# Will this change to a Trainium2 kernel pass its check?

The kernel runs 3 model parts in a row (gemma270, modernb, openelm) on the 8 cores of one Trainium2 chip. It is written with Tile and Bass and kept as a source tree under src/, which a build step joins into one file. The check builds it, runs it in the instruction-level simulator with the race detector on, and compares the outputs with a reference. The source before the change passes.

## The change

~~~diff
--- a/src/common/stream.py
+++ b/src/common/stream.py
@@ -1,8 +1,15 @@
 from src.common.arena import BF16
-RING = 12
+RING, PIECE, WINDOW = 32, 5 * 1024, 3
+class Load:
+    def __init__(self, tensor, dst, src, span):
+        self.tensor, self.dst, self.src, self.span = tensor, dst, src, span
+    def pieces(self):
+        count = self.dst.shape[1]
+        step = max(1, PIECE * count // (self.span.stop - self.span.start))
+        return [slice(i, min(i + step, count)) for i in range(0, count, step)]
 class Stream:
     def __init__(self, k):
-        self.k, self.shelf, self.loads, self.sent, self.live = k, k.arena.shelf["ring"], [], 0, {}
+        self.k, self.shelf, self.loads, self.sent, self.piece, self.live = k, k.arena.shelf["ring"], [], 0, 0, {}
         self.sems = [k.tc.alloc_semaphore(f"stream{i}") for i in range(RING)]
     def plan(self, name, shape, src, rows=None, view=None):
         size = 2
@@ -12,24 +19,38 @@
             self.shelf.reopen()
         first = self.shelf.at
         tensor = self.shelf.put(name, shape, BF16)
-        self.loads.append((tensor, view(tensor[:]) if view else tensor[:rows], src, range(first, self.shelf.at)))
+        self.loads.append(Load(tensor, view(tensor[:]) if view else tensor[:rows], src, range(first, self.shelf.at)))
         return tensor
-    def send(self, most=None):
-        k = self.k
-        while self.sent < len(self.loads) and most != 0:
-            tensor, dst, src, span = self.loads[self.sent]
-            if any(span.start < other.stop and other.start < span.stop for other in self.live.values()):
+    def ready(self, most):
+        out = []
+        for load in self.loads[self.sent : self.sent + (most or len(self.loads))]:
+            if any(load.span.start < other.stop and other.start < load.span.stop for other in self.live.values()):
                 break
-            sem = self.sems[self.sent % RING]
-            with k.tc.tile_critical(name=f"stream{self.sent}", done={(sem, 16): [tensor[:]]}):
-                k.nc.sync.dma_start(dst, src).then_inc(sem, 16)
-            self.live[tensor.name] = span
-            self.sent += 1
-            most = most and most - 1
-    def free(self, *tensors):
+            self.live[load.tensor.name] = load.span
+            out.append(load)
+        return out
+    def send(self, most=None, behind=()):
+        nc, loads, table, under_way = self.k.nc, self.ready(most), {}, []
+        if not loads:
+            return
+        with self.k.tc.tile_critical(name=f"stream{self.sent}", done=table):
+            if behind:
+                nc.sync.keepalive_nop([nc.sync.lower_ap(t[:]) for t in behind])
+            for load in loads:
+                for piece in load.pieces():
+                    if len(under_way) >= WINDOW:
+                        nc.sync.wait_ge(*under_way[-WINDOW])
+                    sem = self.sems[self.piece % RING]
+                    under_way.append((sem, 16 * sum(sem is other for other, _ in under_way) + 16))
+                    nc.sync.dma_start(load.dst[:, piece], load.src[:, piece]).then_inc(sem, 16)
+                    table[under_way[-1]] = [load.tensor[:]]
+                    self.piece += 1
+                self.sent += 1
+            table[under_way[-1]].extend(t[:] for t in behind)
+    def free(self, *tensors, behind=()):
         for tensor in tensors:
             del self.live[tensor.name]
-        self.send()
+        self.send(behind=behind)
 def packed(matrix, rows=128):
     return matrix.rearrange("(p c) n -> p c n", p=rows)
 def blocks(matrix, rows=128):
--- a/src/gemma/config.py
+++ b/src/gemma/config.py
@@ -7,7 +7,7 @@
         self.name, self.first, self.n = name, first, count
         self.tiles = range(first // 32, (first + count) // 32)
         self.keys = range(first // 16, (first + count) // 16)
-        self.half = HT // 4
+        self.turns = -(-HT * count // 512)
 A, B = Group("a", 0, 64), Group("b", 64, 96)
 GROUPS = (A, B)
 OWNER = [g for g in GROUPS for _ in g.keys]
@@ -19,8 +19,8 @@
 TURN = (4, 5)
 MIX = 6
 OUT = {A: (7, 6), B: (7, 6)}
-GATE = {A: (0, 1, 2, 3), B: (4, 5, 2, 3)}
-DOWN = {A: (0, 1), B: (6, 7)}
+GATE = {A: ((0, 2), (1, 3)), B: ((4, 5), (0, 2), (1, 3), (4, 5))}
+DOWN = {A: (6, 7), B: (0, 1)}
 def runs(b):
     tiles = list(range(2 * b + 2))
     return [tiles[i : i + 4] for i in range(0, len(tiles), 4)]
--- a/src/gemma/gate.py
+++ b/src/gemma/gate.py
@@ -4,26 +4,18 @@
 from src.gemma.config import CH, GATE, HT
 ACT = mybir.ActivationFunctionType
 ALU = mybir.AluOpType
-def project(k, l, t, w):
-    nc, n = k.nc, t.n
-    banks = [k.arena.bank[i] for i in GATE[t.g]]
-    with Section(k, f"g{l}_gate_{t.g.name}") as s:
-        made = []
-        for i in range(HT // 4):
-            gel, own = t.gel[i % 2], banks[2 * (i % 2) : 2 * (i % 2) + 2]
-            if i > 1:
-                s.wait(nc.tensor, made[i - 2])
-            for bank, wt in zip(own, (w.gate, w.up)):
-                for j in range(4):
-                    for ch in range(CH):
-                        mm = nc.tensor.matmul(wide(bank, [4, n])[:, j, :], wt[:, ch, 4 * i + j :: HT], t.h[:, ch, :], start=ch == 0, stop=ch == CH - 1)
-                if wt is w.gate:
-                    s.wait(nc.scalar, s.pe(mm))
-            upped = s.pe(mm)
-            if i > 1:
-                s.wait(nc.scalar, made[i - 2])
-            gelled = s.act(nc.scalar.activation(gel[:], wide(own[0], [4, n]), ACT.Gelu_apprx_tanh))
-            s.wait(nc.vector, upped, gelled)
-            made.append(s.dve(nc.vector.tensor_tensor(t.hid[:, 4 * i : 4 * i + 4, :], gel[:], wide(own[1], [4, n]), ALU.mult)))
-        s.ends(pe=[w.gate, w.up, t.h, *banks], act=[banks[0], banks[2], *t.gel], dve=[banks[1], banks[3], *t.gel, t.hid])
+def project(k, l, t, w, i):
+    nc, n, gel, tiles = k.nc, t.n, t.gel[i % 2], HT // t.g.turns
+    bg, bu = (k.arena.bank[j] for j in GATE[t.g][i])
+    with Section(k, f"g{l}_gate_{t.g.name}{i}") as s:
+        for bank, wt in ((bg, w.gate), (bu, w.up)):
+            for j in range(tiles):
+                for ch in range(CH):
+                    mm = nc.tensor.matmul(wide(bank, [tiles, n])[:, j, :], wt[:, ch, tiles * i + j :: HT], t.h[:, ch, :], start=ch == 0, stop=ch == CH - 1)
+            if wt is w.gate:
+                s.wait(nc.scalar, s.pe(mm))
+        gelled = s.act(nc.scalar.activation(gel[:], wide(bg, [tiles, n]), ACT.Gelu_apprx_tanh))
+        s.wait(nc.vector, s.pe(mm), gelled)
+        s.dve(nc.vector.tensor_tensor(t.hid[:, tiles * i : tiles * i + tiles, :], gel[:], wide(bu, [tiles, n]), ALU.mult))
+        s.ends(pe=[w.gate, w.up, t.h, bg, bu], act=[bg, gel], dve=[bu, gel, t.hid])
 
--- a/src/gemma/plan.py
+++ b/src/gemma/plan.py
@@ -31,7 +31,7 @@
         self.qt = work("g_qt" + s, [P, HALVES, HEADS, n])
         self.qu = work("g_qu" + s, [P, HALVES, HEADS, n])
         end, k.arena.shelf["work"].at = k.arena.shelf["work"].at, back
-        self.gel = [work(f"g_gel{i}" + s, [P, 4, n]) for i in range(2)]
+        self.gel = [work(f"g_gel{i}" + s, [P, HT // g.turns, n]) for i in range(2)]
         self.hid = work("g_hid" + s, [P, HT, n])
         assert k.arena.shelf["work"].at <= end
         k.arena.shelf["work"].at = end
--- a/src/gemma/query.py
+++ b/src/gemma/query.py
@@ -19,20 +19,18 @@
             s.wait(nc.scalar, asked)
             gained = s.act(nc.scalar.activation(t.qg[:, e], pq, ACT.Copy, scale=pl.qnorm.cols[:, e, l : l + 1]))
             s.act(nc.scalar.activation(t.qsq[:, e].rearrange("p b h a -> p h b a"), pq.rearrange("p h (b a) -> p h b a", a=32), ACT.Square))
-            s.wait(nc.gpsimd, gained)
-            cosed = s.pool(nc.gpsimd.tensor_tensor(t.qt[:, e], t.qg[:, e], t.cos[:].unsqueeze(1).broadcast_to([128, HEADS, n]), ALU.mult))
-        s.wait(nc.vector, gained)
+            s.wait(nc.vector, gained)
+            s.dve(nc.vector.tensor_tensor(t.qt[:, e], t.qg[:, e], t.cos[:].unsqueeze(1).broadcast_to([128, HEADS, n]), ALU.mult))
         for e in range(HALVES):
             turned = s.dve(nc.vector.tensor_tensor(t.qu[:, e], t.qg[:, 1 - e], t.sin[:, e, :].unsqueeze(1).broadcast_to([128, HEADS, n]), ALU.mult))
-        s.wait(nc.vector, turned, cosed)
+        s.wait(nc.vector, turned)
         for e in range(HALVES):
             split = [a[:, e].rearrange("p h (b a) -> p h b a", a=32) for a in (t.qt, t.qu)]
             s.dve(nc.vector.tensor_tensor(t.q[:, e].rearrange("p b h a -> p h b a"), *split, ALU.add))
         s.ends(
             pe=[w.q, t.h, *banks],
             act=[*banks, t.qg, t.qsq, pl.qnorm.cols],
-            pool=[t.qg, t.cos, t.qt],
-            dve=[t.qg, t.sin, t.qt, t.qu, t.q],
+            dve=[t.qg, t.cos, t.sin, t.qt, t.qu, t.q],
         )
 def roots(k, l, t):
     nc, c, n, bank = k.nc, k.c, t.n, k.arena.bank[ROWS[t.g]]
--- a/src/schedule.py
+++ b/src/schedule.py
@@ -1,3 +1,4 @@
+from functools import partial
 from src.common import consts, exchange, gains, matrices
 from src.common.arena import BF16, Arena
 from src.common.order import Lanes
@@ -31,11 +32,10 @@
     pid = nc.sync.partition_id()
     for g in GROUPS:
         load.rows(k, pl.tok[g], pid)
-    k.stream.send(2)
+    k.stream.send(3)
     load.small(k, pid)
     for g in GROUPS:
         load.turns(k, pl.tok[g], pid)
-    k.stream.send()
     consts.build(k)
     nc.scalar.preload_act_table_set("natural_log_exp_and_others")
     for g in GROUPS:
@@ -51,7 +51,6 @@
 def gemma(k, l):
     nc, pl, w = k.nc, k.g, k.gw[l]
     a, b = (pl.tok[g] for g in GROUPS)
-    last = l == 1
     for t in (a, b):
         kv.project(k, l, t, w)
         exchange.gather(
@@ -60,29 +59,34 @@
             (pl.vals[t.g][:], t.vs[:], "R (c p) f -> S (R p) c f", {"p": 16}),
         )
         query.project(k, l, t, w)
+    for t in (a, b):
         query.roots(k, l, t)
-    k.stream.free(w.k, w.v, w.q)
-    for t in (a, b):
-        for i in t.g.tiles:
-            attn.score(k, l, t, i)
-            attn.turn(k, l, t, i)
-            attn.mix(k, l, t, i)
-    for t in (a, b):
-        proj.out(k, l, t, w)
-        norm.post(k, f"g{l}_out", t, OUT[t.g], pl.norm[2 + l])
-        norm.pre(k, f"g{l}_out", t, OUT[t.g][1], pl.norm[4 + l])
+    k.stream.free(w.k, w.v, w.q, behind=[pl.keys[B], pl.vals[B]])
+    score, turn, mix = ({i: partial(f, k, l, t, i) for t in (a, b) for i in t.g.tiles} for f in (attn.score, attn.turn, attn.mix))
+    score[0](), score[1](), turn[0](), score[2](), mix[0](), turn[1](), mix[1]()
+    proj.out(k, l, a, w)
+    score[3](), turn[2]()
+    norm.post(k, f"g{l}_out", a, OUT[A], pl.norm[2 + l])
+    mix[2](), score[4](), turn[3]()
+    norm.pre(k, f"g{l}_out", a, OUT[A][0], pl.norm[4 + l])
+    mix[3](), turn[4](), mix[4]()
+    proj.out(k, l, b, w)
     k.stream.free(w.o)
+    norm.post(k, f"g{l}_out", b, OUT[B], pl.norm[2 + l])
+    norm.pre(k, f"g{l}_out", b, OUT[B][1], pl.norm[4 + l])
     nc.scalar.preload_act_table_set("gelu_apprx_tanh_and_others")
     for t in (a, b):
-        gate.project(k, l, t, w)
+        for i in range(t.g.turns):
+            gate.project(k, l, t, w, i)
     k.stream.free(w.gate, w.up)
     nc.scalar.preload_act_table_set("natural_log_exp_and_others")
     for t in (a, b):
         proj.down(k, l, t, w)
+    k.stream.free(w.down)
+    for t in (a, b):
         norm.post(k, f"g{l}_down", t, DOWN[t.g], pl.norm[6 + l])
-        if not last:
+        if l == 0:
             norm.pre(k, f"g{l}_down", t, DOWN[t.g][1], pl.norm[1])
-    k.stream.free(w.down)
 def modernb(k):
     nc, pl, w = k.nc, k.m, k.mw
     a, b = (k.g.tok[g] for g in GROUPS)
~~~

## Review

The diff alters the tile g_gel in src/gemma/plan.py, where its shape becomes HT // g.turns wide and an assertion compares the work shelf with end. Which tiles share the work shelf with g_gel and g_hid, and how large are they for each group?

~~~text
$ cat -n src/gemma/plan.py | sed -n '1,75p'
1	from src.common.arena import F32, P
2	from src.common.gains import Gains
3	from src.common.stream import couples, packed
4	from src.gemma.config import CH, D, GROUPS, HALVES, HEADS, HT
5	class Tokens:
6	    def __init__(self, k, g):
7	        work, n, s = k.arena.shelf["work"].put, g.n, "_" + g.name
8	        self.g, self.n = g, n
9	        self.rows = work("g_rows" + s, [n, D])
10	        self.turns = work("g_turns" + s, [n, 2, P])
11	        self.x = work("g_x" + s, [P, CH, n], F32)
12	        self.sq = work("g_sq" + s, [P, CH, n])
13	        self.rs = work("g_rs" + s, [P, n], F32)
14	        self.y = work("g_y" + s, [P, CH, n], F32)
15	        self.h = work("g_h" + s, [P, CH, n])
16	        self.cos = work("g_cos" + s, [P, n])
17	        self.sin = work("g_sin" + s, [P, 2, n])
18	        self.kg = work("g_kg" + s, [P, HALVES, n])
19	        self.ksq = work("g_ksq" + s, [P, HALVES, n])
20	        self.kt = work("g_kt" + s, [P, HALVES, n], F32)
21	        self.ku = work("g_ku" + s, [P, HALVES, n], F32)
22	        self.rk = work("g_rk" + s, [P, n], F32)
23	        self.ks = work("g_ks" + s, [P, HALVES, n])
24	        self.vs = work("g_vs" + s, [n, 256])
25	        self.q = work("g_q" + s, [P, HALVES, n // 32, HEADS, 32])
26	        self.rq = work("g_rq" + s, [P, n // 32], F32)
27	        self.mix = work("g_mix" + s, [P, HALVES, HEADS, n])
28	        back = k.arena.shelf["work"].at
29	        self.qg = work("g_qg" + s, [P, HALVES, HEADS, n])
30	        self.qsq = work("g_qsq" + s, [P, HALVES, n // 32, HEADS, 32])
31	        self.qt = work("g_qt" + s, [P, HALVES, HEADS, n])
32	        self.qu = work("g_qu" + s, [P, HALVES, HEADS, n])
33	        end, k.arena.shelf["work"].at = k.arena.shelf["work"].at, back
34	        self.gel = [work(f"g_gel{i}" + s, [P, 4, n]) for i in range(2)]
35	        self.hid = work("g_hid" + s, [P, HT, n])
36	        assert k.arena.shelf["work"].at <= end
37	        k.arena.shelf["work"].at = end
38	class Plan:
39	    def __init__(self, k):
40	        work, wire, const = (k.arena.shelf[n].put for n in ("work", "wire", "const"))
41	        self.tok = {g: Tokens(k, g) for g in GROUPS}
42	        self.p = [work(f"g_p{i}", [P, 1280]) for i in range(2)]
43	        self.pt = [work(f"g_pt{i}", [P, 10, P]) for i in range(2)]
44	        self.diag = [work(f"g_diag{i}", [P, P]) for i in range(2)]
45	        self.stat = [work(f"g_stat{i}", [P, 16], F32) for i in range(2)]
46	        self.keys = {g: wire(f"g_keys_{g.name}", [P, 8, HALVES, g.n]) for g in GROUPS}
47	        self.vals = {g: wire(f"g_vals_{g.name}", [P, g.n // 16, 256]) for g in GROUPS}
48	        self.causal = const("g_causal", [P, 256])
49	        self.places = const("g_places", [P, 257], F32)
50	        self.norm = Gains(k, "g_norm", ["gemma270_g_" + n for n in ("a", "a2", "m", "m2")], D, True, 1.0, D**0.5)
51	        self.qnorm = Gains(k, "g_qnorm", ["gemma270_g_qn"], 256, False, 0.0, 16.0 * 0.0625)
52	        self.knorm = Gains(k, "g_knorm", ["gemma270_g_kn"], 256, False, 0.0, 16.0)
53	class Weights:
54	    def __init__(self, k, layer):
55	        def plan(name, rows, cols, split=packed, view=None):
56	            return k.stream.plan(f"g{layer}_{name}", [P, rows // P, cols], split(k.ins["gemma270_w_" + name][layer, :, :]), view=view)
57	        self.k, self.v, self.q = plan("k", D, 256), plan("v", D, 256), plan("q", D, 1024)
58	        self.o = plan("o", 1024, D, couples, lambda t: t.rearrange("p (h e) n -> p h e n", e=2))
59	        self.gate, self.up, self.down = plan("gate", D, 2048), plan("up", D, 2048), plan("down", 2048, D)
~~~

Per group, g_gel and g_hid start again at back, where g_qg starts, and the assertion keeps them within the end of g_qu; w_gate is 2048 wide, and those lines did not give HT. The diff edits src/gemma/config.py: which HT enters turns = -(-HT * count // 512), and does HT // turns times turns equal HT for counts 64 and 96?

~~~text
$ cat -n src/gemma/config.py | sed -n '1,40p'
1	D, CH = 640, 5
2	HEADS, HALVES = 4, 2
3	HT = 16
4	EPS = 1e-6
5	class Group:
6	    def __init__(self, name, first, count):
7	        self.name, self.first, self.n = name, first, count
8	        self.tiles = range(first // 32, (first + count) // 32)
9	        self.keys = range(first // 16, (first + count) // 16)
10	        self.half = HT // 4
11	A, B = Group("a", 0, 64), Group("b", 64, 96)
12	GROUPS = (A, B)
13	OWNER = [g for g in GROUPS for _ in g.keys]
14	ENTER = {A: (0, 1, 2), B: (3, 4, 5)}
15	KV = {A: (0, 1, 2), B: (5, 6, 7)}
16	QUERY = {A: (3, 4), B: (0, 1)}
17	ROWS = {A: 2, B: 7}
18	SCORE = {0: (0,), 1: (1,), 2: (2, 3), 3: (0, 1), 4: (2, 3, 0)}
19	TURN = (4, 5)
20	MIX = 6
21	OUT = {A: (7, 6), B: (7, 6)}
22	GATE = {A: (0, 1, 2, 3), B: (4, 5, 2, 3)}
23	DOWN = {A: (0, 1), B: (6, 7)}
24	def runs(b):
25	    tiles = list(range(2 * b + 2))
26	    return [tiles[i : i + 4] for i in range(0, len(tiles), 4)]
~~~

src/gemma/config.py gives HT = 16: count 64 yields 2 turns of 8 tiles, count 96 yields ceil(1536/512) = 3 turns of 5, covering 15 of 16 rows of g_hid_b, though GATE[B] lists four pairs. Where in src/ are hid, turns, gel, half and the shared query tiles read or written, and does any line fill the sixteenth row?

~~~text
$ grep -rnE '\.hid\b|\bhid\b|\.turns|\.gel\b|\.half|\.qu\b|\bGATE\b|\bDOWN\b|\bOUT\b' src
src/modernb/config.py:14:MIX, OUT, MEAN, SUMS = 5, 6, 7, 0
src/modernb/config.py:15:GATE = (1, 2, 3, 4)
src/modernb/config.py:16:DOWN, ROWS = 5, 6
src/modernb/mlp.py:4:from src.modernb.config import CH, DOWN, GATE, HT, OWN, ROWS
src/modernb/mlp.py:9:    banks = [k.arena.bank[i] for i in GATE]
src/modernb/mlp.py:14:            gel, own = pl.gel[i % 2], banks[2 * (i % 2) : 2 * (i % 2) + 2]
src/modernb/mlp.py:28:            made.append(s.dve(nc.vector.tensor_tensor(pl.hid[:, 3 * i : 3 * i + 3, :], gel[:], wide(own[1], [3, OWN]), ALU.mult)))
src/modernb/mlp.py:30:        s.ends(pe=[w.gate, w.up, pl.h2, *banks], act=[banks[0], banks[2], *pl.gel], dve=[banks[1], banks[3], *pl.gel, pl.hid])
src/modernb/mlp.py:33:    by, br = (k.arena.bank[i] for i in (DOWN, ROWS))
src/modernb/mlp.py:38:                mm = nc.tensor.matmul(y[:, m, :], w.down[:, i, m::CH], pl.hid[:, i, :], start=i == 0, stop=i == HT - 1)
src/modernb/mlp.py:45:        s.ends(pe=[w.down, pl.hid, pl.y, c.eye, by, br], dve=[pl.x, pl.y, pl.rows, by, br])
src/modernb/plan.py:12:        self.turns = {OWN: side("m_turns_own", [OWN, 2, P]), HALO: side("m_turns_halo", [HALO, 2, P])}
src/modernb/plan.py:25:        self.qb, self.qt, self.qu = (work("m_" + n, [P, PAIRS, OWN]) for n in ("qb", "qt", "qu"))
src/modernb/plan.py:36:        self.gel = [work(f"m_gel{i}", [P, 3, OWN]) for i in range(2)]
src/modernb/plan.py:37:        self.hid = work("m_hid", [P, HT, OWN])
src/modernb/enter.py:12:            for dst, block in ((pl.turns[OWN], pid), (pl.turns[HALO][:64], (pid + 7) % 8), (pl.turns[HALO][64:], (pid + 1) % 8)):
src/modernb/enter.py:19:        s.ends(load=[*pl.turns.values(), pl.norm.raw, pl.norm2.raw, pl.places])
src/modernb/enter.py:36:            rows = pl.turns[n]
src/modernb/enter.py:46:        s.ends(dve=[*pl.turns.values(), pl.cos, pl.sin, *banks], pe=[*pl.turns.values(), c.eye, *banks])
src/modernb/qkv.py:46:        turned = s.dve(nc.vector.tensor_tensor(pl.qu[:], pr, pl.sin[:, HALO:].unsqueeze(1).broadcast_to(every), ALU.mult))
src/modernb/qkv.py:49:            s.dve(nc.vector.tensor_tensor(pl.q[lo : lo + 64, :, lo : lo + 64], pl.qt[lo : lo + 64], pl.qu[lo : lo + 64], ALU.add))
src/modernb/qkv.py:50:        s.ends(pe=[w.q, pl.h[OWN], pl.qb, k.turn64, raw, rot], act=[pl.qb, raw], dve=[pl.qb, pl.qt, pl.qu, pl.q, pl.cos, pl.sin, rot])
src/modernb/out.py:5:from src.modernb.config import CH, D, EPS, MEAN, OUT, OWN, PAIRS, SUMS
src/modernb/out.py:9:    by, bm, bs = (k.arena.bank[i] for i in (OUT, MEAN, SUMS))
src/schedule.py:6:from src.gemma.config import A, B, D, DOWN, ENTER, GROUPS, OUT
src/schedule.py:37:        load.turns(k, pl.tok[g], pid)
src/schedule.py:72:        norm.post(k, f"g{l}_out", t, OUT[t.g], pl.norm[2 + l])
src/schedule.py:73:        norm.pre(k, f"g{l}_out", t, OUT[t.g][1], pl.norm[4 + l])
src/schedule.py:82:        norm.post(k, f"g{l}_down", t, DOWN[t.g], pl.norm[6 + l])
src/schedule.py:84:            norm.pre(k, f"g{l}_down", t, DOWN[t.g][1], pl.norm[1])
src/gemma/proj.py:4:from src.gemma.config import CH, DOWN, HALVES, HEADS, HT, OUT
src/gemma/proj.py:8:    project(k, f"g{l}_out_{t.g.name}", t, OUT[t.g], pairs, [w.o, t.mix])
src/gemma/proj.py:10:    project(k, f"g{l}_down_{t.g.name}", t, DOWN[t.g], [(w.down[:, i, :], t.hid[:, i, :]) for i in range(HT)], [w.down, t.hid])
src/gemma/query.py:26:            turned = s.dve(nc.vector.tensor_tensor(t.qu[:, e], t.qg[:, 1 - e], t.sin[:, e, :].unsqueeze(1).broadcast_to([128, HEADS, n]), ALU.mult))
src/gemma/query.py:29:            split = [a[:, e].rearrange("p h (b a) -> p h b a", a=32) for a in (t.qt, t.qu)]
src/gemma/query.py:35:            dve=[t.qg, t.sin, t.qt, t.qu, t.q],
src/gemma/config.py:10:        self.half = HT // 4
src/gemma/config.py:21:OUT = {A: (7, 6), B: (7, 6)}
src/gemma/config.py:22:GATE = {A: (0, 1, 2, 3), B: (4, 5, 2, 3)}
src/gemma/config.py:23:DOWN = {A: (0, 1), B: (6, 7)}
(70 lines in all)
~~~

src/gemma/proj.py line 10 reads all HT rows of t.hid, but the print stopped at 40 of 70 lines, so writers of hid in src/gemma stay unproved. Which lines under src/gemma write hid, and does anything still read half after the diff removes it?

~~~text
$ grep -rnE 'hid\b|\.half|\.gel\b|memset' src/gemma
src/gemma/proj.py:10:    project(k, f"g{l}_down_{t.g.name}", t, DOWN[t.g], [(w.down[:, i, :], t.hid[:, i, :]) for i in range(HT)], [w.down, t.hid])
src/gemma/config.py:10:        self.half = HT // 4
src/gemma/gate.py:13:            gel, own = t.gel[i % 2], banks[2 * (i % 2) : 2 * (i % 2) + 2]
src/gemma/gate.py:27:            made.append(s.dve(nc.vector.tensor_tensor(t.hid[:, 4 * i : 4 * i + 4, :], gel[:], wide(own[1], [4, n]), ALU.mult)))
src/gemma/gate.py:28:        s.ends(pe=[w.gate, w.up, t.h, *banks], act=[banks[0], banks[2], *t.gel], dve=[banks[1], banks[3], *t.gel, t.hid])
src/gemma/plan.py:34:        self.gel = [work(f"g_gel{i}" + s, [P, 4, n]) for i in range(2)]
src/gemma/plan.py:35:        self.hid = work("g_hid" + s, [P, HT, n])
~~~

src/gemma/proj.py line 10 was the reader that the wide grep found for the rows of t.hid, and lines 8 and 10 take the banks OUT and DOWN. What does project do with these pairs, and which engine waits and bank uses does it declare for the moved calls?

~~~text
$ cat -n src/gemma/proj.py | sed -n '1,40p'
1	from concourse import mybir
2	from src.common.arena import wide
3	from src.common.order import Section
4	from src.gemma.config import CH, DOWN, HALVES, HEADS, HT, OUT
5	ACT = mybir.ActivationFunctionType
6	def out(k, l, t, w):
7	    pairs = [(w.o[:, 2 * h + e, :], t.mix[:, e, h, :]) for h in range(HEADS) for e in range(HALVES)]
8	    project(k, f"g{l}_out_{t.g.name}", t, OUT[t.g], pairs, [w.o, t.mix])
9	def down(k, l, t, w):
10	    project(k, f"g{l}_down_{t.g.name}", t, DOWN[t.g], [(w.down[:, i, :], t.hid[:, i, :]) for i in range(HT)], [w.down, t.hid])
11	def project(k, name, t, banks, pairs, read):
12	    nc, n, bank = k.nc, t.n, k.arena.bank[banks[0]]
13	    with Section(k, name) as s:
14	        y = wide(bank, [CH, n])
15	        for m in range(CH):
16	            for i, (wt, act) in enumerate(pairs):
17	                mm = nc.tensor.matmul(y[:, m, :], wt[:, m::CH], act, start=i == 0, stop=i == len(pairs) - 1)
18	        s.wait(nc.scalar, s.pe(mm))
19	        s.act(nc.scalar.activation(t.sq[:], y, ACT.Square))
20	        s.ends(pe=[*read, bank], act=[bank, t.sq])
~~~

In src/gemma the tile hid is written in gate.py line 27 alone, half is read nowhere there, and proj.py lines 12 to 17 feed all 16 rows into matmuls. The next hazard from the diff is the stream's done table with piece semaphores: where does lib/ handle tile_critical and done?

~~~text
$ grep -rnE 'tile_critical|\bdone\b|keepalive_nop' lib/concourse
(library or docs, not printed)
~~~

The grep pointed to lib/concourse/tile_rust.pyi lines 849 to 854 for the signature of tile_critical with done, and to line 673 for waits. What does its description require of a done table with several semaphores for one tensor, of entries added in the body, and of semaphore counts on reuse?

~~~text
$ cat -n lib/concourse/tile_rust.pyi | sed -n '846,915p'
(library or docs, not printed)
~~~

Lines 849 to 855 of lib/concourse/tile_rust.pyi hold the bare signature with no rule for done. What do the pages in docs/ say of done, its dictionary of semaphores and values, and the semaphores' state when the body starts?

~~~text
$ grep -rnE 'done=|done table|`done`|then_inc.*tile_critical|stale|uninit|unwritten' docs
(library or docs, not printed)
~~~

The grep pointed to docs/trainium-docs/programming-models/02-tile.md lines 118 to 160: done values count from the section's entry, sections may share a semaphore, and a tile listed at more than one key counts as done once every one of those values is reached. What do the following rules say of the done dict, of the body and of the entry?

~~~text
$ cat -n docs/trainium-docs/programming-models/02-tile.md | sed -n '116,172p'
(library or docs, not printed)
~~~

02-tile.md line 147 lets the body add to a done dict that is created right before its section, and counts the values from the entry. The diff's gate and query code use Section, imported from src/common/order.py: what do its waits and ends do?

~~~text
$ cat -n src/common/order.py | sed -n '1,75p'
1	LANES = ("pe", "act", "dve", "pool", "load")
2	SETS = 8
3	class Lanes:
4	    def __init__(self, tc):
5	        self.sets = [{lane: tc.alloc_semaphore(f"s{i}_{lane}") for lane in LANES} for i in range(SETS)]
6	        self.turn = 0
7	    def next(self):
8	        self.turn += 1
9	        return self.sets[self.turn % SETS]
10	class Section:
11	    def __init__(self, k, name):
12	        self.k, self.name = k, name
13	        self.count, self.seen, self.table = dict.fromkeys(LANES, 0), {}, {}
14	    def __enter__(self):
15	        self.sems = self.k.lanes.next()
16	        self.guard = self.k.tc.tile_critical(name=self.name, done=self.table)
17	        self.guard.__enter__()
18	        return self
19	    def __exit__(self, *error):
20	        return self.guard.__exit__(*error)
21	    def mark(self, lane, inst, by=1):
22	        inst.then_inc(self.sems[lane], by)
23	        self.count[lane] += by
24	        return lane, self.count[lane]
25	    def pe(self, inst):
26	        return self.mark("pe", inst)
27	    def act(self, inst):
28	        return self.mark("act", inst)
29	    def dve(self, inst):
30	        return self.mark("dve", inst)
31	    def pool(self, inst):
32	        return self.mark("pool", inst)
33	    def load(self, inst):
34	        return self.mark("load", inst, 16)
35	    def wait(self, engine, *points):
36	        for lane, n in points:
37	            if self.seen.get((id(engine), lane), 0) < n:
38	                self.seen[id(engine), lane] = n
39	                engine.wait_ge(self.sems[lane], n)
40	    def done(self, point, *tensors):
41	        lane, n = point
42	        self.table.setdefault((self.sems[lane], n), []).extend(t[:] for t in tensors)
43	    def ends(self, **lanes):
44	        for lane in LANES:
45	            if self.count[lane]:
46	                self.done((lane, self.count[lane]), *lanes.pop(lane, ()))
47	        assert not lanes, f"{self.name}: no marks on {list(lanes)}"
~~~

src/common/order.py lines 35 to 47 hold the methods wait, done and ends; the waits and the tiles that the gate gives them stand in the diff of gate.py. The diff now calls score[2] ahead of mix[0], and plan.py doubles p, pt, diag and stat: in src/gemma/attn.py, does score[2] overwrite a tile that mix[0] still needs?

~~~text
$ cat -n src/gemma/attn.py | sed -n '1,75p'
1	from concourse import mybir
2	from src.common.arena import wide
3	from src.common.order import Section
4	from src.gemma.config import HALVES, HEADS, MIX, OWNER, SCORE, TURN, runs
5	ACT = mybir.ActivationFunctionType
6	ALU = mybir.AluOpType
7	AX = mybir.AxisListType
8	def score(k, l, t, b):
9	    nc, pl, c, own = k.nc, k.g, k.c, b - t.g.tiles[0]
10	    keys, p, stat = pl.keys, pl.p[b % 2], pl.stat[b % 2]
11	    banks = [k.arena.bank[i] for i in SCORE[b]]
12	    rq, top, floor = t.rq[:, own : own + 1], stat[:, 3:4], stat[:, 4:5]
13	    with Section(k, f"g{l}_score{b}") as s:
14	        for i, run in enumerate(runs(b)):
15	            g, out, last = OWNER[run[0]], wide(banks[i], [128 * len(run)]), run[-1] == 2 * b + 1
16	            lo = 16 * (run[0] - g.keys[0])
17	            for e in range(HALVES):
18	                kk = keys[g][:, :, e, lo : lo + 16 * len(run)].rearrange("p r (c a) -> p c r a", a=16)
19	                mm = nc.tensor.matmul(out, t.q[:, e, own].rearrange("p h a -> p (h a)"), kk, start=e == 0, stop=e == 1)
20	                if last and e == 0:
21	                    nc.tensor.matmul(out[:, 128 * len(run) - 256 :], c.ident(), pl.causal[:], start=False, stop=False)
22	            scored = s.pe(mm)
23	            s.wait(nc.vector, scored)
24	            topped = s.dve(nc.vector.tensor_reduce(stat[:, i : i + 1], out, AX.X, ALU.max))
25	        s.wait(nc.vector, topped)
26	        if len(banks) > 1:
27	            topped = s.dve(nc.vector.tensor_reduce(top, stat[:, : len(banks)], AX.X, ALU.max))
28	            s.wait(nc.vector, topped)
29	        floored = s.dve(nc.vector.scalar_tensor_tensor(floor, top if len(banks) > 1 else stat[:, 0:1], -1.0, rq, ALU.mult, ALU.mult))
30	        s.wait(nc.scalar, floored)
31	        for i, run in enumerate(runs(b)):
32	            out = wide(banks[i], [128 * len(run)])
33	            s.act(nc.scalar.activation(p[:, 128 * run[0] : 128 * run[-1] + 128], out, ACT.Exp, bias=floor, scale=rq, accum_out=stat[:, 5 + i : 6 + i]))
34	        seen = [keys[g] for g in dict.fromkeys(OWNER[run[0]] for run in runs(b))]
35	        s.ends(pe=[t.q, *seen, c.eye, pl.causal, *banks], dve=[*banks, stat, t.rq], act=[*banks, p, stat, t.rq])
36	def turn(k, l, t, b):
37	    nc, pl, c = k.nc, k.g, k.c
38	    p, pt, diag, stat = (a[b % 2] for a in (pl.p, pl.pt, pl.diag, pl.stat))
39	    banks = [k.arena.bank[i] for i in TURN]
40	    with Section(k, f"g{l}_turn{b}") as s:
41	        n = len(runs(b))
42	        total, inv = stat[:, 8:9], stat[:, 9:10]
43	        if n > 1:
44	            s.wait(nc.vector, s.dve(nc.vector.tensor_reduce(total, stat[:, 5 : 5 + n], AX.X, ALU.add)))
45	        s.wait(nc.vector, s.dve(nc.vector.reciprocal(inv, total if n > 1 else stat[:, 5:6])))
46	        s.wait(nc.tensor, s.dve(nc.vector.tensor_scalar(diag[:], c.ident(), inv, None, ALU.mult)))
47	        copied = []
48	        for i, run in enumerate(runs(b)):
49	            out = wide(banks[i % 2], [len(run), 128])
50	            if i > 1:
51	                s.wait(nc.tensor, copied[i - 2])
52	            for j, kt in enumerate(run):
53	                mm = nc.tensor.matmul(out[:, j, :], p[:, 128 * kt : 128 * kt + 128], diag[:], start=True, stop=True)
54	            turned = s.pe(mm)
55	            dst = pt[:, run[0] : run[-1] + 1, :]
56	            if i % 2:
57	                s.wait(nc.vector, turned)
58	                copied.append(s.dve(nc.vector.tensor_copy(dst, out)))
59	            else:
60	                s.wait(nc.scalar, turned)
61	                copied.append(s.act(nc.scalar.activation(dst, out, ACT.Copy)))
62	        s.ends(pe=[p, diag, *banks[:n]], dve=[stat, c.eye, diag, *([pt, banks[1]] if n > 1 else [])], act=[pt, banks[0]])
63	def mix(k, l, t, b):
64	    nc, pl, own = k.nc, k.g, b - t.g.tiles[0]
65	    vals, pt, bank = pl.vals, pl.pt[b % 2], k.arena.bank[MIX]
66	    with Section(k, f"g{l}_mix{b}") as s:
67	        out = wide(bank, [HALVES, HEADS, 32])
68	        for e in range(HALVES):
69	            for kt in range(2 * b + 2):
70	                v = vals[OWNER[kt]][:, kt - OWNER[kt].keys[0], e::2]
71	                mm = nc.tensor.matmul(out[:, e].rearrange("p h a -> p (h a)"), v, pt[:, kt, :], start=kt == 0, stop=kt == 2 * b + 1)
72	        s.wait(nc.vector, s.pe(mm))
73	        s.dve(nc.vector.tensor_copy(t.mix[:, :, :, 32 * own : 32 * own + 32], out))
74	        seen = [vals[g] for g in dict.fromkeys(OWNER[: 2 * b + 2])]
75	        s.ends(pe=[*seen, pt, bank], dve=[bank, t.mix])
~~~

src/gemma/attn.py lines 10, 38 and 65 show score writes p and stat while mix reads pt, written by turn, so score[2] ahead of mix[0] overwrites nothing mix needs. The diff's Load slices dst and src along dimension one: in src/common/stream.py, do the layouts and shelf spans allow those pieces?

~~~text
$ cat -n src/common/stream.py | sed -n '1,50p'
1	from src.common.arena import BF16
2	RING = 12
3	class Stream:
4	    def __init__(self, k):
5	        self.k, self.shelf, self.loads, self.sent, self.live = k, k.arena.shelf["ring"], [], 0, {}
6	        self.sems = [k.tc.alloc_semaphore(f"stream{i}") for i in range(RING)]
7	    def plan(self, name, shape, src, rows=None, view=None):
8	        size = 2
9	        for n in shape[1:]:
10	            size *= n
11	        if self.shelf.at + size > self.shelf.end:
12	            self.shelf.reopen()
13	        first = self.shelf.at
14	        tensor = self.shelf.put(name, shape, BF16)
15	        self.loads.append((tensor, view(tensor[:]) if view else tensor[:rows], src, range(first, self.shelf.at)))
16	        return tensor
17	    def send(self, most=None):
18	        k = self.k
19	        while self.sent < len(self.loads) and most != 0:
20	            tensor, dst, src, span = self.loads[self.sent]
21	            if any(span.start < other.stop and other.start < span.stop for other in self.live.values()):
22	                break
23	            sem = self.sems[self.sent % RING]
24	            with k.tc.tile_critical(name=f"stream{self.sent}", done={(sem, 16): [tensor[:]]}):
25	                k.nc.sync.dma_start(dst, src).then_inc(sem, 16)
26	            self.live[tensor.name] = span
27	            self.sent += 1
28	            most = most and most - 1
29	    def free(self, *tensors):
30	        for tensor in tensors:
31	            del self.live[tensor.name]
32	        self.send()
33	def packed(matrix, rows=128):
34	    return matrix.rearrange("(p c) n -> p c n", p=rows)
35	def blocks(matrix, rows=128):
36	    return matrix.rearrange("(c p) n -> p c n", p=rows)
37	def couples(matrix, rows=128):
38	    return matrix.rearrange("(c p e) n -> p c e n", p=rows, e=2)
~~~

src/common/stream.py lines 33 to 38 put the c axis second in the source, and the gemma shapes and view in plan.py lines 56 to 58 do so in the tile, so matching pieces can be sliced there; line 14 gives each load its shelf bytes. The stream, query and attention hazards lack a firing line, while g_hid_b lacks a writer for row 15. How does the check end on the changed kernel?

## Verdict

1. The change derives turns and tiles per turn from the group size. With HT = 16 (config.py 3, 11), A has ceil(1024/512) = 2 turns of 8. B has ceil(1536/512) = 3 turns of 16 // 3 = 5, so GATE[B]'s fourth pair goes unused.
2. Before, gate.py line 27 wrote four blocks of 4, all 16 rows of t.hid. Now B writes rows 0 to 14. The grep over src/gemma shows gate.py as the one writer of hid there; proj.py lines 10 and 17 feed all 16 rows to the tensor engine.
3. In plan.py 28-37, counted in n-element units from back, two gels take 10 and row 15 of hid_b lies at 25 to 26. g_qu_b spans 24 to 32 and query.py line 26 wrote it. The assertion holds (26 <= 32; A 32 <= 32). No line found in src/gemma fills row 15 through g_hid_b.
4. Attention order: score[2] before mix[0] is safe, since mix reads pt (attn.py 65) and score writes p and stat (10); turn[2] follows mix[0].
5. Stream: done values count from section entry, and the body may add to a dict created right before the section (02-tile.md 147), as the table in send is; the source layouts of stream.py 33-38 allow the slices. Queue blocking behind the gathers was not read to its end and stays open, likely harmless. The norm banks were not read either.
6. The heaviest risk is row 15: proj.down for B likely reads bytes that are now another tensor's.

Forecast: bad read.

## The check

~~~text
tile_stack_gemma270_modernb_openelm.py: 36 modules, 1565 lines
E   concourse.bass_interp.WorkerFailure: Worker process crashed during simulation: 1 (exit code 1), 2 (exit code 1), 3 (exit code 1), 4 (exit code 1), 5 (exit code 1), 6 (exit code 1), 7 (exit code 1), 8 (exit code 1)
E   Worker 1 raised RuntimeError: Attempt to read data for sbuf tensor timed_kernel/g_hid_b_154 (id: 65) accessed memory that's potentially conflicting with
E     - timed_kernel/g_qu_b_151 (debug: Some(OpDebugInfo(OpDebugInfoData { op_name: None, tensorizer_id: None, filename: Some("tile_stack_gemma270_modernb_openelm.py"), lineno: Some(40), bass_funcname: Some("common_arena__Arena.at"), kernel_name: Some("test_tile_stack_gemma270_modernb_openelm:timed_kernel"), 
E    [len(self.mem_ids) = 209]
E   caused by RuntimeError: in instruction I-1764: OpDebugInfo(OpDebugInfoData { op_name: None, tensorizer_id: None, filename: Some("tile_stack_gemma270_modernb_openelm.py"), lineno: Some(656), bass_funcname: Some("gemma_proj__project"), kernel_name: Some("test_tile_stack_gemma270_modernb_openelm:timed_kernel"), 
E   (The other workers' errors are in this exception's `raised`, and on stderr.)
1 failed
~~~

## Finding the cause

The check ended in a read of g_hid_b whose bytes conflict with g_qu_b, in instruction I-1764 of gemma_proj__project, as the step count of 15 rows suggested. Which lines of the changed src/ use the group's turns, and do they agree on rows per turn and on the pairs in GATE?

~~~text
$ grep -rnE 'g\.turns|self\.turns|tiles \* i|GATE = |hid\b' src
src/modernb/config.py:15:GATE = (1, 2, 3, 4)
src/modernb/mlp.py:28:            made.append(s.dve(nc.vector.tensor_tensor(pl.hid[:, 3 * i : 3 * i + 3, :], gel[:], wide(own[1], [3, OWN]), ALU.mult)))
src/modernb/mlp.py:30:        s.ends(pe=[w.gate, w.up, pl.h2, *banks], act=[banks[0], banks[2], *pl.gel], dve=[banks[1], banks[3], *pl.gel, pl.hid])
src/modernb/mlp.py:38:                mm = nc.tensor.matmul(y[:, m, :], w.down[:, i, m::CH], pl.hid[:, i, :], start=i == 0, stop=i == HT - 1)
src/modernb/mlp.py:45:        s.ends(pe=[w.down, pl.hid, pl.y, c.eye, by, br], dve=[pl.x, pl.y, pl.rows, by, br])
src/modernb/plan.py:12:        self.turns = {OWN: side("m_turns_own", [OWN, 2, P]), HALO: side("m_turns_halo", [HALO, 2, P])}
src/modernb/plan.py:37:        self.hid = work("m_hid", [P, HT, OWN])
src/schedule.py:79:        for i in range(t.g.turns):
src/gemma/proj.py:10:    project(k, f"g{l}_down_{t.g.name}", t, DOWN[t.g], [(w.down[:, i, :], t.hid[:, i, :]) for i in range(HT)], [w.down, t.hid])
src/gemma/config.py:10:        self.turns = -(-HT * count // 512)
src/gemma/config.py:22:GATE = {A: ((0, 2), (1, 3)), B: ((4, 5), (0, 2), (1, 3), (4, 5))}
src/gemma/gate.py:8:    nc, n, gel, tiles = k.nc, t.n, t.gel[i % 2], HT // t.g.turns
src/gemma/gate.py:14:                    mm = nc.tensor.matmul(wide(bank, [tiles, n])[:, j, :], wt[:, ch, tiles * i + j :: HT], t.h[:, ch, :], start=ch == 0, stop=ch == CH - 1)
src/gemma/gate.py:19:        s.dve(nc.vector.tensor_tensor(t.hid[:, tiles * i : tiles * i + tiles, :], gel[:], wide(bu, [tiles, n]), ALU.mult))
src/gemma/gate.py:20:        s.ends(pe=[w.gate, w.up, t.h, bg, bu], act=[bg, gel], dve=[bu, gel, t.hid])
src/gemma/plan.py:10:        self.turns = work("g_turns" + s, [n, 2, P])
src/gemma/plan.py:34:        self.gel = [work(f"g_gel{i}" + s, [P, HT // g.turns, n]) for i in range(2)]
src/gemma/plan.py:35:        self.hid = work("g_hid" + s, [P, HT, n])
src/openelm/mlp.py:21:        s.dve(nc.vector.tensor_tensor(pl.hid[:], pl.gate[:], pu, ALU.mult))
src/openelm/mlp.py:22:        s.ends(pe=[w.gate, w.up, pl.every, *banks], act=[pl.gate, banks[0]], dve=[pl.gate, pl.hid, banks[1]])
src/openelm/mlp.py:29:                mm = nc.tensor.matmul(y[:, m, :], w.down[:, i, m::CH], pl.hid[:, i, :], start=i == 0, stop=i == HT - 1)
src/openelm/mlp.py:32:        s.ends(pe=[w.down, pl.hid, bank], dve=[pl.part, bank])
src/openelm/plan.py:43:        self.gate, self.hid = (work("e_" + n, [HP, HT, ALL]) for n in ("gate", "hid"))
~~~

The grep shows gate.py lines 8, 14 and 19, plan.py line 34 and schedule.py line 79 all derive from g.turns, while GATE in config.py line 22 holds two pairs for A and four for B. Does a count of turns that divides HT fill all rows and let the check pass?

The message names a read of g_hid_b in gemma_proj__project whose bytes conflict with g_qu_b. src/gemma/config.py line 10, added by the change, rounds HT * count / 512 up: for B, 16 * 96 / 512 = 3. gate.py line 8 then takes HT // 3 = 5 rows per turn, so line 19 writes 3 * 5 = 15 rows of t.hid, and row 15 is left out. plan.py lines 32 to 35 lay that row on bytes of g_qu_b, filled earlier by query.project. proj.down, at proj.py line 10, reads all HT rows and meets those bytes. For A, 2 turns of 8 cover 16. With HT // turns rows in each turn, all rows are covered where the turns divide HT; the fewest such turns that also fit 512 columns are 2 for A and 4 for B, as GATE already lists.

~~~diff
--- a/src/gemma/config.py
+++ b/src/gemma/config.py
@@ -7,7 +7,7 @@
         self.name, self.first, self.n = name, first, count
         self.tiles = range(first // 32, (first + count) // 32)
         self.keys = range(first // 16, (first + count) // 16)
-        self.turns = -(-HT * count // 512)
+        self.turns = next(i for i in range(1, HT + 1) if HT % i == 0 and HT // i * count <= 512)
 A, B = Group("a", 0, 64), Group("b", 64, 96)
 GROUPS = (A, B)
 OWNER = [g for g in GROUPS for _ in g.keys]
~~~

The kernel likely passes: A keeps 2 turns of 8 rows and B gets 4 turns of 4, so gate.project writes all 16 rows of g_hid_b before proj.down reads them. The 4 * 96 = 384 columns fit a bank's 512.

~~~text
tile_stack_gemma270_modernb_openelm.py: 36 modules, 1565 lines
Relative error of output 0 in the simulator: 5.852e-03
Relative error of output 1 in the simulator: 6.634e-03
Relative error of output 2 in the simulator: 6.999e-03
1 passed
~~~

## Why

In the changed src/gemma/config.py, line 10 gives group B 16 * 96 / 512 = 3 turns, which does not divide 16. Line 8 of gate.py then takes 16 // 3 = 5 rows per turn, so line 19 writes 15 of the 16 rows of g_hid_b. In plan.py the sixteenth row lies on bytes of g_qu_b, which query.project writes, and proj.down reads all 16. The failing run named g_hid_b, g_qu_b and gemma_proj__project, though no row number was printed. Replacing line 10 alone, which gives B 4 turns of 4 rows, made the check pass. Here the gate wrote all 16 rows of hid for both groups in the source before and in the version that passed, and 15 for B in the one that failed.

Read before the verdict: src/gemma/plan.py:1-75, src/gemma/config.py:1-40, src/gemma/proj.py:1-40, lib/concourse/tile_rust.pyi:846-915, docs/trainium-docs/programming-models/02-tile.md:116-172, src/common/order.py:1-75, src/gemma/attn.py:1-75, src/common/stream.py:1-50.
